# Will this change to a Trainium2 kernel pass its check?

The kernel runs 3 model parts in a row (loftr, citri, dsdec) on the 8 cores of one Trainium2 chip. It is written with Tile and Bass and kept as a source tree under src/, which a build step joins into one file. The check builds it, runs it in the instruction-level simulator with the race detector on, and compares the outputs with a reference. The source before the change passes.

## The change

~~~diff
--- a/src/citri/config.py
+++ b/src/citri/config.py
@@ -3,5 +3,5 @@
 FIRST = 1
 CONV_N = 139
 NEXT = slice(117, 128, 2)
-VEC = dict(taps=0, g_a=88, b_a=96, b_up=104, b_down=120, b_sq=128, b_ex=129, ls=137)
+VEC = dict(taps=0, g_a=88, b_a=96, b_up=104, b_down=112, b_sq=120, b_ex=121, ls=129)
 
--- a/src/citri/ffn.py
+++ b/src/citri/ffn.py
@@ -1,43 +1,65 @@
 from src.citri.config import VEC
-from src.citri.load import PIECES, WDOWN, WUP
-from src.common import stream
+from src.citri.load import WDOWN, WUP
+from src.common import exchange, stream
 from src.common.ops import AF, OP
-def up(k, n):
+HALF = 16
+def pair(k, n, up, down):
+    a = k.a
+    exchange.to_partner(k, k.credit, ((k.dve, n.dve, a.h3p[:], a.h3[:], k.pair[0]), (k.act, down + 4, a.precv[:, 0:4, :], a.c2q[:, 0:4, :], k.pair[1]),
+                                      (k.act, down + 8, a.precv[:, 4:8, :], a.c2q[:, 4:8, :], k.pair[2])))
+def up(k, n, own):
     nc, a = k.nc, k.a
-    for o in range(16):
+    x, hid, width = (a.h3, a.hid2, 129) if own else (a.h3p, a.hidp, 128)
+    if not own:
+        nc.tensor.wait_ge(k.pair[0], HALF)
+    for o in range(8):
         out = a.f32(o % 4)
+        if o >= 4 or not own:
+            nc.tensor.wait_ge(k.act, n.act + o - 3)
+        for i in range(8):
+            if o == 0 and own:
+                nc.tensor.wait_ge(k.dve, n.dve - 7 + i)
+                if i % 4 == 0:
+                    stream.wait(nc.tensor, k, WUP + i // 4)
+            ins = nc.tensor.matmul(out[:, 0:width], a.wup[:, i, o * 128:o * 128 + 128], x[:, i, 0:width], start=i == 0, stop=i == 7)
+        ins.then_inc(k.pe, 1)
+        if own:
+            at = VEC["b_up"] + o
+            nc.vector.wait_ge(k.pe, n.pe + o + 1)
+            nc.vector.tensor_tensor(a.gb2[:, o:o + 1], out[:, 128:129], a.vc2[:, at:at + 1], OP.add).then_inc(k.dve, 1)
+            nc.scalar.wait_ge(k.dve, n.dve + o + 1)
+        nc.scalar.wait_ge(k.pe, n.pe + o + 1)
+        nc.scalar.activation(out=hid[:, o, :], in_=out[:, 0:128], func=AF.Gelu_apprx_tanh, bias=a.gb2[:, o:o + 1]).then_inc(k.act, 1)
+    return n._replace(pe=n.pe + 8, act=n.act + 8, dve=n.dve + (8 if own else 0))
+def partial(k, n):
+    nc, a = k.nc, k.a
+    nc.tensor.wait_ge(k.dve, n.dve)
+    stream.wait(nc.tensor, k, WDOWN)
+    for o in range(8):
+        out = a.f32(4 + o % 4)[:, 0:128]
         if o >= 4:
             nc.tensor.wait_ge(k.act, n.act + o - 3)
         for i in range(8):
             if o == 0:
-                nc.tensor.wait_ge(k.dve, n.dve - 7 + i)
-                if i % 2 == 0:
-                    stream.wait(nc.tensor, k, WUP + i // 2)
-            ins = nc.tensor.matmul(out[:, 0:129], a.wup[:, i, o * 128:o * 128 + 128], a.h3[:, i, :], start=i == 0, stop=i == 7)
+                nc.tensor.wait_ge(k.act, n.act - 7 + i)
+            ins = nc.tensor.matmul(out, a.wdown[:, i, o * 128:o * 128 + 128], a.hidp[:, i, :], start=i == 0, stop=i == 7)
         ins.then_inc(k.pe, 1)
-        at = VEC["b_up"] + o
-        nc.vector.wait_ge(k.pe, n.pe + o + 1)
-        nc.vector.tensor_tensor(a.gb2[:, o:o + 1], out[:, 128:129], a.vc2[:, at:at + 1], OP.add).then_inc(k.dve, 1)
-        nc.scalar.wait_ge(k.dve, n.dve + o + 1)
-        nc.scalar.activation(out=a.hid2[:, o, :], in_=out[:, 0:128], func=AF.Gelu_apprx_tanh, bias=a.gb2[:, o:o + 1]).then_inc(k.act, 1)
-    return n._replace(pe=n.pe + 16, act=n.act + 16, dve=n.dve + 16)
+        nc.scalar.wait_ge(k.pe, n.pe + o + 1)
+        nc.scalar.copy(a.c2q[:, o, :], out).then_inc(k.act, 1)
+    return n._replace(pe=n.pe + 8, act=n.act + 8)
 def down(k, n):
     nc, a = k.nc, k.a
-    nc.tensor.wait_ge(k.dve, n.dve)
+    nc.tensor.wait_ge(k.act, n.act - 8)
     for o in range(8):
-        out = a.f32(4 + o % 4)[:, 0:128]
+        out = a.f32(o % 4)[:, 0:128]
         if o >= 4:
-            nc.tensor.wait_ge(k.act, n.act + o - 3)
-        for i in range(16):
-            if o == 0:
-                nc.tensor.wait_ge(k.act, n.act - 15 + i)
-                for p, (lo, hi) in enumerate(PIECES):
-                    if i == lo:
-                        stream.wait(nc.tensor, k, WDOWN[p])
-            ins = nc.tensor.matmul(out, a.wdown[:, i, o * 128:o * 128 + 128], a.hid2[:, i, :], start=i == 0, stop=i == 15)
+            nc.tensor.wait_ge(k.dve, n.dve + o - 3)
+        for i in range(8):
+            ins = nc.tensor.matmul(out, a.wdown[:, i, o * 128:o * 128 + 128], a.hid2[:, i, :], start=i == 0, stop=i == 7)
         ins.then_inc(k.pe, 1)
-        nc.scalar.wait_ge(k.pe, n.pe + o + 1)
+        nc.vector.wait_ge(k.pair[1 + o // 4], HALF)
+        nc.vector.wait_ge(k.pe, n.pe + o + 1)
         bias = a.vc2[:, VEC["b_down"] + o:VEC["b_down"] + o + 1]
-        nc.scalar.activation(out=a.yT[:, o, :], in_=out, func=AF.Identity, bias=bias, accum_out=a.ysum[:, o:o + 1]).then_inc(k.act, 1)
-    return n._replace(pe=n.pe + 8, act=n.act + 8)
+        nc.vector.scalar_tensor_tensor(a.yT[:, o, :], out, bias, a.precv[:, o, :], OP.add, OP.add, accum_out=a.ysum[:, o:o + 1]).then_inc(k.dve, 1)
+    return n._replace(pe=n.pe + 8, dve=n.dve + 8)
 
--- a/src/citri/gate.py
+++ b/src/citri/gate.py
@@ -6,9 +6,9 @@
     nc, a = k.nc, k.a
     nc.gpsimd.wait_ge(k.pool, n.pool)
     nc.gpsimd.tensor_copy(a.e2s[:, 48:72].rearrange("p (b c) -> p b c", b=4), a.y0o[:, :, NEXT]).then_inc(mark, 1)
-    nc.gpsimd.wait_ge(k.act, n.act)
+    nc.gpsimd.wait_ge(k.dve, n.dve)
     nc.gpsimd.tensor_copy(a.e2s[:, 0:48].rearrange("p (b c) -> p b c", b=8), a.yT[:, :, NEXT]).then_inc(mark, 1)
-    nc.vector.wait_ge(k.act, n.act)
+    nc.vector.wait_ge(k.dve, n.dve)
     nc.vector.tensor_copy(a.ysb[:], a.ysum[:]).then_inc(k.dve, 1)
     stream.wait(nc.tensor, k, WSQ)
     nc.tensor.wait_ge(k.dve, n.dve + 1)
--- a/src/citri/load.py
+++ b/src/citri/load.py
@@ -1,13 +1,10 @@
 from src.common import consts, stream
-WUP, WDOWN, WSQ, WEX = 4, (8, 9, 12, 13), 10, 11
-PIECES = ((0, 6), (6, 8), (8, 12), (12, 16))
-def second(k, counts):
+WUP, WDOWN, WSQ, WEX = 4, 6, 7, 8
+def second(k, o):
     a, ins = k.a, k.ins
     up, down = (ins[f"citri_w_{v}0"].rearrange("(b p) c -> p b c", p=128) for v in ("up", "down"))
-    ups = [(a.wup[:, 2 * i:2 * i + 2, :], up[:, 2 * i:2 * i + 2, :], ()) for i in range(4)]
-    downs = [(a.wdown[:, lo:hi, :], down[:, lo:hi, :], ((k.pe, at),)) for (lo, hi), at in zip(PIECES, counts)]
-    squeeze = [(a.wsq[:], ins["citri_w_sq0"].rearrange("(b p) c -> p b c", p=128), ()), (a.wex[:], ins["citri_w_ex0"][:, :], ())]
-    return ups + downs[:2] + squeeze + downs[2:]
+    return [*((a.wup[:, 4 * i:4 * i + 4, :], up[:, 4 * i:4 * i + 4, :], ()) for i in range(2)), (a.wdown[:], down, ((k.pe, o),)),
+            (a.wsq[:], ins["citri_w_sq0"].rearrange("(b p) c -> p b c", p=128), ()), (a.wex[:], ins["citri_w_ex0"][:, :], ())]
 def vectors(k):
     consts.rows(k.nc.sync, k.small[1], k.a.vr2, [k.ins["citri_taps0"]])
     consts.rows(k.nc.sync, k.small[2], k.a.vr2b, [k.ins["citri_" + v] for v in ("g_a0", "b_a0", "b_up0", "b_down0", "b_sq0", "b_ex0", "ls0")])
@@ -17,8 +14,8 @@
     return consts.turn(k, n, k.a.vr2, 88, 7, k.a.vc2[:, 0:88])
 def columns(k, n):
     k.nc.tensor.wait_ge(k.small[2], 112)
-    n = consts.turn(k, n, k.a.vr2b, 57, 2, k.a.vc2[:, 88:145])
+    n = consts.turn(k, n, k.a.vr2b, 49, 2, k.a.vc2[:, 88:137])
     k.nc.scalar.wait_ge(k.act, n.act)
-    k.nc.scalar.mul(k.a.gl[:, 0, :], k.a.vc2[:, 137:145], 0.5).then_inc(k.act, 1)
+    k.nc.scalar.mul(k.a.gl[:, 0, :], k.a.vc2[:, 129:137], 0.5).then_inc(k.act, 1)
     return n._replace(act=n.act + 1)
 
--- a/src/common/arena.py
+++ b/src/common/arena.py
@@ -25,8 +25,8 @@
 ]
 KEEP = [("y0c", [128, 4, 182], BF), ("y0o", [128, 4, 160], BF), ("y0r", [128, 2, 512], BF)]
 ACT2 = [
-    ("ub", [128, 8, 128], BF), ("c2", [128, 8, 128], BF), ("c2q", [128, 8, 128], BF), ("mu2", [128, 128], F32), ("rs3", [128, 128], F32), ("h3", [128, 8, 129], BF), ("gb2", [128, 16], F32),
-    ("hid2", [128, 16, 128], BF), ("yT", [128, 8, 128], BF), ("ysum", [128, 8], F32), ("ysb", [128, 8], BF),
+    ("ub", [128, 8, 128], BF), ("c2", [128, 8, 128], BF), ("c2q", [128, 8, 128], BF), ("mu2", [128, 128], F32), ("rs3", [128, 128], F32), ("h3", [128, 8, 129], BF), ("gb2", [128, 8], F32), ("h3p", [128, 8, 129], BF),
+    ("hid2", [128, 8, 128], BF), ("hidp", [128, 8, 128], BF), ("precv", [128, 8, 128], BF), ("yT", [128, 8, 128], BF), ("ysum", [128, 8], F32), ("ysb", [128, 8], BF),
     ("e2s", [128, 73], BF), ("e2r", [128, 8, 73], BF), ("sq", [128, 4], F32), ("sqb", [128, 1], BF), ("gl", [128, 3, 8], F32),
     ("y1T", [128, 8, 128], BF), ("y1r", [128, 1024], BF),
 ]
@@ -42,12 +42,14 @@
     ("xn", [128, 16, 48], F32), ("xnq", [128, 16, 48], BF), ("xg2", [128, 16, 48], BF), ("r4", [128, 48], F32),
     ("gt", [128, 3, 48], F32), ("tt", [128, 3, 48], F32), ("ut", [128, 3, 48], F32), ("hid3", [128, 3, 48], BF), ("fs", [128, 96], BF),
 ]
-W1 = [("wk", [128, 4, 512], BF), ("wv", [128, 4, 512], BF), ("wq", [128, 4, 512], BF), ("wo", [128, 4, 512], BF),
-      ("wmup", [128, 4, 1024], BF), ("wmdown", [128, 8, 512], BF)]
-W1B = [("wdown", [128, 16, 1024], BF)]
-W1C = [("wgate", [128, 16, 384], BF), ("wupg", [128, 16, 384], BF)]
-W2 = [("wup", [128, 8, 2048], BF)]
-W2B = [*((f"wuv{b}", [128, 2048], BF) for b in range(4)), ("wo3", [128, 16, 256], BF), ("hidall", [128, 8, 144], BF), ("fall", [128, 8, 96], BF)]
+W1 = [("wk", [128, 4, 512], BF), ("wv", [128, 4, 512], BF), ("wq", [128, 4, 512], BF), ("wo", [128, 4, 512], BF)]
+W1B = [("wdown", [128, 8, 1024], BF)]
+W1C = [("wo3", [128, 16, 256], BF), ("hidall", [128, 8, 144], BF), ("fall", [128, 8, 96], BF)]
+W2 = [("wmup", [128, 4, 1024], BF), ("wmdown", [128, 8, 512], BF)]
+W2B = [("wgate", [128, 16, 384], BF)]
+W3 = [("wup", [128, 8, 1024], BF)]
+W3B = [(f"wuv{b}", [128, 2048], BF) for b in range(4)]
+W4 = [("wupg", [128, 16, 384], BF)]
 DIAG = [("diag", [128, 8, 11, 128], BF)]
 DIAGB = [("latT", [128, 6, 4, 513], BF)]
 OWN = [("wq3", [128, 16, 384], BF), ("wsq", [128, 8, 128], BF), ("wex", [128, 1024], BF), *((f"lat{b}", [128, 4, 512], BF) for b in range(6)), ("rot", [128, 6, 4, 64], BF),
@@ -71,6 +73,9 @@
     put("w1c", d, W1C, e - d)
     f = put("w2", e, W2)
     put("w2b", e, W2B, f - e)
+    h = put("w3", f, W3)
+    put("w3b", f, W3B, h - f)
+    f = put("w4", h, W4)
     g = max(put("diag", f, DIAG), put("diagb", f, DIAGB))
     put("own", g, OWN)
     put("late", g, LATE, 12288)
--- a/src/common/exchange.py
+++ b/src/common/exchange.py
@@ -27,8 +27,8 @@
 def target(arm, rank):
     pa = BY_CORE[arm.logical - arm.logical % 8 + rank].pa
     return dict(pid=pa.pnc, routing_id=pa.rid, dma_engine_mask=get_dma_mask_from_physical(arm.pa.phys, pa.phys))
-def engines(arm):
-    return bin(target(arm, 0)["dma_engine_mask"]).count("1")
+def engines(arm, rank=0):
+    return bin(target(arm, rank)["dma_engine_mask"]).count("1")
 def arrivals(count):
     (total,) = {sum(engines(BY_CORE[c + r]) for r in range(1, 8)) for c in range(0, CHIP_ARMS, 8)}
     return total * count
@@ -44,6 +44,16 @@
             pool.nop().then_inc(far, arrivals(len(places[rank])))
             for sem, count in ends:
                 pool.wait_ge(sem, engines(arm) * count)
+def to_partner(k, credit, pieces):
+    pool = k.nc.gpsimd
+    for arm in pool.switch_core_id(n=CHIP_ARMS):
+        other = target(arm, arm.logical % 8 ^ 1)
+        assert engines(arm, arm.logical % 8 ^ 1) == 16
+        pool.remote_sem_update(remote_sem=credit, local_sem=k.sent[3], **other)
+        pool.wait_ge(credit, 16)
+        for sem, value, dst, src, there in pieces:
+            pool.wait_ge(sem, value)
+            pool.remote_dma(dst, src, remote_sem=there, local_sem=k.sent[3], **other)
 def landed(k, every, far, count, own, mark):
     sp = k.nc.sync
     sp.clobber_nop([sp.lower_ap(every[:, :])])
--- a/src/common/kernel.py
+++ b/src/common/kernel.py
@@ -14,7 +14,8 @@
         self.small = [tc.alloc_semaphore(f"small{i}") for i in range(13)]
         self.fin = [tc.alloc_semaphore(f"fin{i}") for i in range(9)]
         self.far = [tc.alloc_semaphore(f"far{i}", fresh=True) for i in range(3)]
-        self.sent = [tc.alloc_semaphore(f"sent{i}") for i in range(3)]
+        self.sent = [tc.alloc_semaphore(f"sent{i}") for i in range(4)]
+        self.credit, *self.pair = (tc.alloc_semaphore(f"pair{i}", fresh=True) for i in range(4))
         self.own = [tc.alloc_semaphore(f"own{i}") for i in range(2)]
         self.y0 = tc.nc.dram_tensor("y0_every", [1280, 512], BF)
         self.y1 = tc.nc.dram_tensor("y1_every", [1024, 1024], BF)
--- a/src/dsdec/load.py
+++ b/src/dsdec/load.py
@@ -1,6 +1,6 @@
 from src.common import consts
 from src.common.ops import OP
-WQ, WUK, LAT, ROT, WUV, WO, WGATE, WUP, WDOWN = 14, 15, 16, 22, 23, 27, 28, 29, 30
+WQ, WUK, LAT, ROT, WUV, WO, WGATE, WUP, WDOWN = 9, 10, 11, 17, 18, 22, 23, 24, 25
 def vectors(k):
     a, ins, sp = k.a, k.ins, k.nc.sync
     consts.rows(sp, k.small[3], a.vr3, [ins["dsdec_g_a"], ins["dsdec_g_m"]])
@@ -43,14 +43,15 @@
 def second(k):
     a, ins = k.a, k.ins
     return [(a.wq3[:], ins["dsdec_w_q"].rearrange("(b p) c -> p b c", p=128), ()), (a.wuk[:], ins["dsdec_w_uk"].rearrange("(b p) h e -> p b h e", p=128), ()),
-            *(cache(k, b) for b in range(6))]
+            *(cache(k, b) for b in range(4))]
 def latent(k):
     k.nc.scalar.dma_start(out=k.a.wkv[:], in_=k.ins["dsdec_w_kv"].rearrange("(b p) c -> p b c", p=128)).then_inc(k.small[12], 16)
 def third(k):
-    rot = k.ins["dsdec_rot_past"].rearrange("b (p j) c -> p b j c", p=128)
-    return [(k.a.rot[:], rot, ()), *(values(k, b) for b in range(3))]
+    return [cache(k, 4), cache(k, 5), (k.a.rot[:], k.ins["dsdec_rot_past"].rearrange("b (p j) c -> p b j c", p=128), ())]
 def fourth(k):
-    return [values(k, 3), (k.a.wo3[:], k.ins["dsdec_w_o"].rearrange("(b p) c -> p b c", p=128), ()), columns_of(k, k.a.wgate, "gate"), columns_of(k, k.a.wupg, "up")]
+    return [*(values(k, b) for b in range(4)), (k.a.wo3[:], k.ins["dsdec_w_o"].rearrange("(b p) c -> p b c", p=128), ()), columns_of(k, k.a.wgate, "gate")]
+def fifth(k):
+    return [columns_of(k, k.a.wupg, "up")]
 def sixth(k):
     w = k.ins["dsdec_w_down"].rearrange("(r i) c -> i r c", r=8)
     t = k.a.wdown3[:].rearrange("p (r o) c -> p r o c", o=3)
--- a/src/main.py
+++ b/src/main.py
@@ -2,8 +2,9 @@
 from src.common.kernel import Kernel
 CORES = ("core_a", "core_b", "hbm")
 def input_shard_spec():
+    halves = {"citri_w_up0": (None, "hbm"), "citri_b_up0": ("hbm",), "citri_w_down0": ("hbm", None)}
     columns = {"dsdec_" + n: (None, CORES) for n in ("w_q", "w_kv", "w_o", "w_gate", "w_up", "w_down")}
-    return columns | {"dsdec_w_uk": (None, CORES, None), "dsdec_lat_past": (CORES, None, None), "dsdec_rot_past": (CORES, None, None)}
+    return halves | columns | {"dsdec_w_uk": (None, CORES, None), "dsdec_lat_past": (CORES, None, None), "dsdec_rot_past": (CORES, None, None)}
 def tile_stack_loftr_citri_dsdec_kernel(tc, ins, outs):
     schedule.run(Kernel(tc, ins, outs))
 
--- a/src/schedule.py
+++ b/src/schedule.py
@@ -40,7 +40,7 @@
 def second(k, n):
     a = k.a
     with section(k, 1, "01234567", "ident e0 ones5 ones10 eps edge sall sn sd qT neg mixT x brow wo x1b mu1 c1 c1q rs2 h2 gb1 vc1 vc2 diag wmup hid1 wmdown wup "
-                 "wdown wsq wex y0c y0o y0r vr3 vc3 csb cs turn ub mu2 c2 c2q rs3 h3 gb2 hid2 yT ysum ysb wq3 wkv wuk wukT lat0 lat1 lat2 lat3 lat4 lat5 latT qs qpad latz PT",
+                 "wdown wsq wex y0c y0o y0r vr3 vc3 csb cs turn ub mu2 c2 c2q rs3 h3 h3p gb2 hid2 hidp precv yT ysum ysb wq3 wkv wuk wukT lat0 lat1 lat2 lat3 latT qs qpad latz PT",
                  (1, 3, a.e2s[:])):
         stream.behind(k, 1)
         n = load3.columns(k, n)
@@ -48,23 +48,26 @@
         n = norm2.bias(k, n)
         n = conv.diagonals(k, n, range(8))
         n = state.total(k, n)
-        n = q = query.mix(k, n)
+        n = query.mix(k, n)
         n = o = oproj.run(k, n)
         n = mlp.norm(k, n)
-        n = u = mlp.up(k, n)
+        n = mlp.up(k, n)
         n = load3.turn(k, n)
         n = mlp.down(k, n)
         stream.run(k, load.WMUP, load.weights(k, "w_mup", "w_mdown"))
-        stream.run(k, load2.WUP, load2.second(k, (q.pe, o.pe, u.pe, n.pe)))
+        stream.run(k, load2.WUP, load2.second(k, o.pe))
         n = conv.edges(k, n)
         load3.latent(k)
         n = c = conv.run(k, n)
         n = r = out.turn(k, n)
         n = load3.blank(k, n)
         n = norm2.run(k, n, c.pe)
-        n = ffn.up(k, n)
+        ffn.pair(k, n, n.act + 8, n.act + 16)
+        n = ffn.up(k, n, True)
         stream.run(k, load3.WQ, load3.second(k))
+        n = ffn.up(k, n, False)
         n = out.copy(k, n, r.pe)
+        n = ffn.partial(k, n)
         n = ffn.down(k, n)
         n = gate.squeeze(k, n, k.mark[1])
         n = cache.keys(k, n)
@@ -75,9 +78,9 @@
 def third(k, n):
     a = k.a
     with section(k, 2, "01234567", "ident ones5 eps e2r sq sqb vc2 gl wex x3f x3 yT y0o y1T y1r x3q xg vc3 r3 r3c ones10 wq3 wkv qn qr turn wukT rot latT rotT "
-                 "wgate wupg lat3 lat4 lat5 wuv0 wuv1 wuv2", (2, 1, a.kvs[:]), (3, 2, a.qs[:])):
+                 "wgate wupg lat3 lat4 lat5", (2, 1, a.kvs[:]), (3, 2, a.qs[:])):
         stream.behind(k, 2)
-        stream.run(k, load3.ROT, load3.third(k))
+        stream.run(k, load3.LAT + 4, load3.third(k))
         n = gate.excite(k, n)
         consts.warm(k, 0, 16)
         n = gate.forward(k, n)
@@ -92,10 +95,10 @@
         close(k, n, k.fin[2])
     return n
 def fourth(k, n):
-    with section(k, 3, "01234567", "ident eps qall qpad kvall latn lsq gc krt turn latT rotT latz P smx PT lat0 lat1 lat2 lat3 lat4 lat5 ctxT wuv0 wuv1 wuv2 wuv3 wo3 wgate wupg fall y1r y0r",
+    with section(k, 3, "01234567", "ident eps qall qpad kvall latn lsq gc krt turn latT rotT latz P smx PT lat0 lat1 lat2 lat3 lat4 lat5 ctxT wuv0 wuv1 wuv2 wuv3 wo3 wgate fall y1r y0r",
                  (4, 1, k.a.mixs[:]), (8, 1, k.y0[:, :]), rows=k.y1):
         stream.behind(k, 3)
-        stream.run(k, load3.WUV + 3, load3.fourth(k))
+        stream.run(k, load3.WUV, load3.fourth(k))
         n = p = attend.pack(k, n)
         n = final.blank(k, n)
         out2.send(k, k.y1, k.far[1], k.sent[1])
@@ -139,8 +142,11 @@
     stream.release(k)
     n = fourth(k, n)
     sent = ffn3.gather_mix(k)
+    stream.release(k)
     exchange.store(k, k.y0, k.outs[0], sent)
-    with section(k, 4, "4", "wo3 mixall y1r", (5, 1, k.a.os[:]), (9, 1, k.y1[:, :])):
+    with section(k, 4, "4", "wo3 mixall y1r wupg", (5, 1, k.a.os[:]), (9, 1, k.y1[:, :])):
+        stream.behind(k, 4)
+        stream.run(k, load3.WUP, load3.fifth(k))
         n = ffn3.oproj(k, n, k.mark[5])
         out2.keep(k, k.y1, k.own[1])
         exchange.landed(k, k.y1, k.far[1], 2, (k.own[1], 32), k.mark[9])
@@ -148,7 +154,7 @@
     ffn3.gather_o(k)
     stream.release(k)
     with section(k, 5, "235", "oall x3 xn xnq vc3 xg2 ones11 eps r4 wgate wupg wdown3 gt ut tt", (6, 1, k.a.hid3[:])):
-        stream.behind(k, 4)
+        stream.behind(k, 5)
         stream.run(k, load3.WDOWN, load3.sixth(k))
         n = ffn3.norm(k, n)
         n = ffn3.gate(k, n, k.mark[6])
@@ -158,6 +164,7 @@
     with section(k, 6, "014", "hidall wdown3 fall fs xn y2T y2r ident"):
         n = d = ffn3.down(k, n)
         final.send(k, d)
+        k.nc.gpsimd.wait_ge(k.sent[3], 64)
         n = final.total(k, n)
         close(k, n, k.fin[6])
     k.nc.scalar.dma_start(out=k.outs[2][:, :], in_=k.a.y2r[:])
~~~

## Review

The change moves weights in the arena, splits the citri feed-forward between two cores and adds pair semaphores. Where does src/schedule.py place the sections, their tiles and the streams that the change touches?

~~~text
$ cat -n src/schedule.py | sed -n '1,80p'
1	from src.citri import conv, ffn, gate
2	from src.citri import load as load2
3	from src.citri import norm as norm2
4	from src.citri import out as out2
5	from src.common import consts, exchange, softmax, stream
6	from src.common.kernel import CLOSERS, START, close
7	from src.dsdec import attend, cache, final, latent
8	from src.dsdec import ffn as ffn3
9	from src.dsdec import load as load3
10	from src.dsdec import query as query3
11	from src.dsdec.config import SCALE
12	from src.loftr import kv, load, mlp, norm, oproj, out, query, state
13	def section(k, i, banks, names, *ready, rows=None):
14	    done = {(k.fin[i], CLOSERS): k.a.pick(names, banks) + ([rows[:, :]] if rows else [])} | {(k.mark[m], value): [tensor] for m, value, tensor in ready}
15	    return k.tc.tile_critical(name=f"section{i}", done=done)
16	def first(k):
17	    with section(k, 0, "01234567", "ident ones5 ones10 ones11 e0 eps edge x vr1 vr1b brow vc1 xh st1 mv1 rs1 hT neg ek kk vv qT sn sd wk wv wq wo "
18	                 "vr2 vr2b vc2 gl vr3 gc csb", (0, 4, k.a.ssend[:])):
19	        load.start(k)
20	        n = consts.fixed(k, START)
21	        k.nc.tensor.wait_ge(k.dve, 1)
22	        consts.warm(k, 3, 60)
23	        n = h = norm.first(k, n)
24	        n = p = kv.project(k, n, 0, h)
25	        n = h = norm.second(k, n)
26	        n = kv.counts(k, n)
27	        n = kv.activate(k, n, 0, p.pe)
28	        n = p = kv.project(k, n, 1, h)
29	        n = kv.activate(k, n, 1, p.pe)
30	        n = kv.state(k, n, k.mark[0])
31	        n = query.project(k, n)
32	        n = load2.taps(k, n)
33	        n = load2.columns(k, n)
34	        n = load.columns(k, n)
35	        n = consts.means(k, n)
36	        n = state.blank(k, n)
37	        consts.warm(k, 3, 24)
38	        close(k, n, k.fin[0])
39	    return n
40	def second(k, n):
41	    a = k.a
42	    with section(k, 1, "01234567", "ident e0 ones5 ones10 eps edge sall sn sd qT neg mixT x brow wo x1b mu1 c1 c1q rs2 h2 gb1 vc1 vc2 diag wmup hid1 wmdown wup "
43	                 "wdown wsq wex y0c y0o y0r vr3 vc3 csb cs turn ub mu2 c2 c2q rs3 h3 gb2 hid2 yT ysum ysb wq3 wkv wuk wukT lat0 lat1 lat2 lat3 lat4 lat5 latT qs qpad latz PT",
44	                 (1, 3, a.e2s[:])):
45	        stream.behind(k, 1)
46	        n = load3.columns(k, n)
47	        n = mlp.bias(k, n)
48	        n = norm2.bias(k, n)
49	        n = conv.diagonals(k, n, range(8))
50	        n = state.total(k, n)
51	        n = q = query.mix(k, n)
52	        n = o = oproj.run(k, n)
53	        n = mlp.norm(k, n)
54	        n = u = mlp.up(k, n)
55	        n = load3.turn(k, n)
56	        n = mlp.down(k, n)
57	        stream.run(k, load.WMUP, load.weights(k, "w_mup", "w_mdown"))
58	        stream.run(k, load2.WUP, load2.second(k, (q.pe, o.pe, u.pe, n.pe)))
59	        n = conv.edges(k, n)
60	        load3.latent(k)
61	        n = c = conv.run(k, n)
62	        n = r = out.turn(k, n)
63	        n = load3.blank(k, n)
64	        n = norm2.run(k, n, c.pe)
65	        n = ffn.up(k, n)
66	        stream.run(k, load3.WQ, load3.second(k))
67	        n = out.copy(k, n, r.pe)
68	        n = ffn.down(k, n)
69	        n = gate.squeeze(k, n, k.mark[1])
70	        n = cache.keys(k, n)
71	        n = cache.latents(k, n, 0, ((3, 5, 7), (4, 6, 1)), ((k.act, n.act), (k.dve, n.dve)))
72	        consts.warm(k, 0, 20)
73	        close(k, n, k.fin[1])
74	    return n
75	def third(k, n):
76	    a = k.a
77	    with section(k, 2, "01234567", "ident ones5 eps e2r sq sqb vc2 gl wex x3f x3 yT y0o y1T y1r x3q xg vc3 r3 r3c ones10 wq3 wkv qn qr turn wukT rot latT rotT "
78	                 "wgate wupg lat3 lat4 lat5 wuv0 wuv1 wuv2", (2, 1, a.kvs[:]), (3, 2, a.qs[:])):
79	        stream.behind(k, 2)
80	        stream.run(k, load3.ROT, load3.third(k))
~~~

The change reorders the weight regions in src/common/arena.py. At what offsets does put place each region, and which tiles lie in each before the change?

~~~text
$ cat -n src/common/arena.py | sed -n '1,80p'
1	from src.common.ops import BF, F32
2	BASE, END = 16640, 229344
3	BANKS = 8
4	def lay(base, *items):
5	    out = {}
6	    for name, shape, dtype in items:
7	        size = 4 if dtype == F32 else 2
8	        for n in shape[1:]:
9	            size *= n
10	        out[name] = (base, shape, dtype)
11	        base += -(-size // 32) * 32
12	    return out, base
13	CONST = [
14	    ("ident", [128, 128], BF), ("ones5", [128, 128], BF), ("ones10", [128, 128], BF), ("ones11", [128, 128], BF),
15	    ("e0", [128, 182], BF), ("edge", [128, 4], F32), ("eps", [128, 2], F32), ("brow", [128, 4, 512], BF),
16	    ("vr1", [8, 128], BF), ("vr1b", [20, 128], BF), ("vc1", [128, 28], F32), ("vr2", [88, 128], BF), ("vr2b", [57, 128], BF), ("vc2", [128, 145], F32),
17	    ("vr3", [32, 128], BF), ("vc3", [128, 32], F32), ("turn", [64, 64], BF), ("gc", [6, 512], BF), ("cs", [64, 2], F32), ("csb", [64, 2], BF),
18	]
19	ACT1 = [
20	    ("x", [128, 2, 512], BF), ("xh", [128, 2, 512], BF), ("st1", [128, 2, 6], F32), ("mv1", [128, 2, 2], F32), ("rs1", [128, 2], F32),
21	    ("hT", [128, 4, 182], BF), ("neg", [128, 2, 512], F32), ("ek", [128, 2, 512], BF), ("kk", [128, 2, 512], BF), ("vv", [128, 2, 4, 129], BF),
22	    ("ssend", [128, 4, 65], BF), ("sall", [128, 8, 260], BF), ("sn", [128, 4, 128], BF), ("sd", [128, 4, 128], BF),
23	    ("qT", [128, 4, 182], BF), ("mixT", [128, 4, 182], BF), ("x1b", [128, 4, 182], BF), ("c1", [128, 4, 182], BF), ("c1q", [128, 4, 182], BF),
24	    ("mu1", [128, 182], F32), ("rs2", [128, 182], F32), ("h2", [128, 4, 183], BF), ("gb1", [128, 8], F32), ("hid1", [128, 8, 182], BF),
25	]
26	KEEP = [("y0c", [128, 4, 182], BF), ("y0o", [128, 4, 160], BF), ("y0r", [128, 2, 512], BF)]
27	ACT2 = [
28	    ("ub", [128, 8, 128], BF), ("c2", [128, 8, 128], BF), ("c2q", [128, 8, 128], BF), ("mu2", [128, 128], F32), ("rs3", [128, 128], F32), ("h3", [128, 8, 129], BF), ("gb2", [128, 16], F32),
29	    ("hid2", [128, 16, 128], BF), ("yT", [128, 8, 128], BF), ("ysum", [128, 8], F32), ("ysb", [128, 8], BF),
30	    ("e2s", [128, 73], BF), ("e2r", [128, 8, 73], BF), ("sq", [128, 4], F32), ("sqb", [128, 1], BF), ("gl", [128, 3, 8], F32),
31	    ("y1T", [128, 8, 128], BF), ("y1r", [128, 1024], BF),
32	]
33	ACT3 = [
34	    ("x3f", [128, 8, 48], F32), ("x3", [128, 8, 48], BF), ("x3q", [128, 8, 48], BF), ("xg", [128, 16, 48], BF), ("r3", [128, 48], F32), ("r3c", [48, 1], F32),
35	    ("qn", [128, 2, 48], BF), ("qr", [64, 2, 48], BF), ("qs", [128, 8, 10, 6], BF), ("qall", [128, 8, 10, 6], BF), ("qpad", [128, 5, 6, 32], BF),
36	    ("kvs", [48, 72], BF), ("kvall", [6, 8, 72], BF), ("latn", [6, 576], BF), ("lsq", [6, 4], F32), ("latz", [128, 6, 512], BF), ("krt", [64, 6], BF),
37	    ("P", [96, 2, 513], BF), ("smx", [96, 2, 8], F32), ("PT", [128, 2, 5, 96], BF), ("ctxT", [128, 4, 96], BF),
38	    ("y2T", [128, 16, 48], BF), ("y2r", [48, 2048], BF), ("rotT", [64, 6, 513], BF),
39	]
40	ACT3B = [
41	    ("mixs", [128, 16, 6], BF), ("mixall", [128, 8, 96], BF), ("os", [128, 2, 48], BF), ("oall", [128, 8, 96], BF),
42	    ("xn", [128, 16, 48], F32), ("xnq", [128, 16, 48], BF), ("xg2", [128, 16, 48], BF), ("r4", [128, 48], F32),
43	    ("gt", [128, 3, 48], F32), ("tt", [128, 3, 48], F32), ("ut", [128, 3, 48], F32), ("hid3", [128, 3, 48], BF), ("fs", [128, 96], BF),
44	]
45	W1 = [("wk", [128, 4, 512], BF), ("wv", [128, 4, 512], BF), ("wq", [128, 4, 512], BF), ("wo", [128, 4, 512], BF),
46	      ("wmup", [128, 4, 1024], BF), ("wmdown", [128, 8, 512], BF)]
47	W1B = [("wdown", [128, 16, 1024], BF)]
48	W1C = [("wgate", [128, 16, 384], BF), ("wupg", [128, 16, 384], BF)]
49	W2 = [("wup", [128, 8, 2048], BF)]
50	W2B = [*((f"wuv{b}", [128, 2048], BF) for b in range(4)), ("wo3", [128, 16, 256], BF), ("hidall", [128, 8, 144], BF), ("fall", [128, 8, 96], BF)]
51	DIAG = [("diag", [128, 8, 11, 128], BF)]
52	DIAGB = [("latT", [128, 6, 4, 513], BF)]
53	OWN = [("wq3", [128, 16, 384], BF), ("wsq", [128, 8, 128], BF), ("wex", [128, 1024], BF), *((f"lat{b}", [128, 4, 512], BF) for b in range(6)), ("rot", [128, 6, 4, 64], BF),
54	       ("wkv", [128, 16, 72], BF), ("wuk", [128, 4, 2, 128], BF), ("wukT", [128, 2, 512], BF)]
55	LATE = [("wdown3", [128, 24, 256], BF)]
56	def plan():
57	    spots, marks = {}, {}
58	    def put(mark, base, items, room=None):
59	        got, end = lay(base, *items)
60	        assert room is None or end <= base + room, (mark, end - base, room)
61	        spots.update(got)
62	        marks[mark] = end
63	        return end
64	    a = put("const", BASE, CONST)
65	    b = max(put("act1", a, ACT1), put("act3", a, ACT3))
66	    c = put("keep", b, KEEP)
67	    d = put("act2", c, ACT2)
68	    put("act3b", c, ACT3B, 12832)
69	    e = put("w1", d, W1)
70	    put("w1b", d, W1B, e - d)
71	    put("w1c", d, W1C, e - d)
72	    f = put("w2", e, W2)
73	    put("w2b", e, W2B, f - e)
74	    g = max(put("diag", f, DIAG), put("diagb", f, DIAGB))
75	    put("own", g, OWN)
76	    put("late", g, LATE, 12288)
77	    return spots, marks
78	class Arena:
79	    def __init__(self, nc):
80	        spots, marks = plan()
~~~

The new regions sum to 16384 times 3 plus 12288, or 61440 bytes, against 65536 before, while ACT2 grows by 2080 plus 2048 minus 32, or 4096. Who else lives there in time, in the rest of src/schedule.py?

~~~text
$ cat -n src/schedule.py | sed -n '80,159p'
80	        stream.run(k, load3.ROT, load3.third(k))
81	        n = gate.excite(k, n)
82	        consts.warm(k, 0, 16)
83	        n = gate.forward(k, n)
84	        n = query3.norm(k, n)
85	        n = load3.pads(k, n)
86	        n = q = query3.project(k, n, k.mark[2])
87	        n = query3.absorb(k, n, k.mark[3])
88	        n = o = out2.own(k, n)
89	        n = cache.latents(k, n, 3, ((2, 3, 4), (5, 6, 0)), ((k.act, q.act), (k.dve, q.dve), (k.mark[2], 1), (k.mark[3], 2)))
90	        n = cache.rotary(k, n, (7, 3, 5))
91	        n = out2.turn(k, n, o.dve)
92	        close(k, n, k.fin[2])
93	    return n
94	def fourth(k, n):
95	    with section(k, 3, "01234567", "ident eps qall qpad kvall latn lsq gc krt turn latT rotT latz P smx PT lat0 lat1 lat2 lat3 lat4 lat5 ctxT wuv0 wuv1 wuv2 wuv3 wo3 wgate wupg fall y1r y0r",
96	                 (4, 1, k.a.mixs[:]), (8, 1, k.y0[:, :]), rows=k.y1):
97	        stream.behind(k, 3)
98	        stream.run(k, load3.WUV + 3, load3.fourth(k))
99	        n = p = attend.pack(k, n)
100	        n = final.blank(k, n)
101	        out2.send(k, k.y1, k.far[1], k.sent[1])
102	        out.keep(k, k.y0, k.own[0])
103	        exchange.landed(k, k.y0, k.far[0], 3, (k.own[0], 48), k.mark[8])
104	        k.nc.tensor.wait_ge(k.pool, p.pool)
105	        k.nc.tensor.wait_ge(k.dve, p.dve)
106	        n = a = attend.scores(k, n, 0, 1)
107	        n = b = attend.scores(k, n, 1, 1)
108	        n = latent.run(k, n, k.small[10])
109	        k.nc.tensor.wait_ge(k.dve, n.dve)
110	        n = c = attend.scores(k, n, 0, 0)
111	        n = d = attend.scores(k, n, 1, 0)
112	        shifted = []
113	        for t, counts in enumerate(((a.pe, c.pe), (b.pe, d.pe))):
114	            n = softmax.shift(k, n, attend.spans(k, t), k.a.smx[:, t, :], SCALE, counts)
115	            shifted.append(n.dve)
116	        scaled = []
117	        for t in range(2):
118	            n = w = attend.weights(k, n, t, shifted[t])
119	            n = softmax.divide(k, n, k.a.P[:, t, :], k.a.smx[:, t, :], w.act)
120	            scaled.append(n.dve)
121	        for t in range(2):
122	            n = attend.turn(k, n, t, scaled[t])
123	        n = attend.context(k, n, k.small[10])
124	        n = attend.mix(k, n, k.mark[4])
125	        close(k, n, k.fin[3])
126	    return n
127	def run(k):
128	    n = first(k)
129	    state.gather(k)
130	    stream.release(k)
131	    n = second(k, n)
132	    gate.gather(k)
133	    stream.release(k)
134	    with k.tc.tile_critical(name="rows", done={(k.mark[10], 1): [k.y0[:, :], k.a.y0r[:]]}):
135	        out.send(k, k.y0, k.far[0], k.sent[0])
136	        k.nc.gpsimd.nop().then_inc(k.mark[10], 1)
137	    n = third(k, n)
138	    query3.scatter(k)
139	    stream.release(k)
140	    n = fourth(k, n)
141	    sent = ffn3.gather_mix(k)
142	    exchange.store(k, k.y0, k.outs[0], sent)
143	    with section(k, 4, "4", "wo3 mixall y1r", (5, 1, k.a.os[:]), (9, 1, k.y1[:, :])):
144	        n = ffn3.oproj(k, n, k.mark[5])
145	        out2.keep(k, k.y1, k.own[1])
146	        exchange.landed(k, k.y1, k.far[1], 2, (k.own[1], 32), k.mark[9])
147	        close(k, n, k.fin[4])
148	    ffn3.gather_o(k)
149	    stream.release(k)
150	    with section(k, 5, "235", "oall x3 xn xnq vc3 xg2 ones11 eps r4 wgate wupg wdown3 gt ut tt", (6, 1, k.a.hid3[:])):
151	        stream.behind(k, 4)
152	        stream.run(k, load3.WDOWN, load3.sixth(k))
153	        n = ffn3.norm(k, n)
154	        n = ffn3.gate(k, n, k.mark[6])
155	        close(k, n, k.fin[5])
156	    sent = ffn3.gather_hidden(k)
157	    exchange.store(k, k.y1, k.outs[1], sent)
158	    with section(k, 6, "014", "hidall wdown3 fall fs xn y2T y2r ident"):
159	        n = d = ffn3.down(k, n)
~~~

The first plan lines show the regions but not the streams. The diff renumbers stream pieces to 4, 6, 7, 8 and 9 onward. How does src/common/stream.py number, release, wait and hold back the pieces?

~~~text
$ cat -n src/common/stream.py | sed -n '1,60p'
1	from src.common.kernel import RING
2	def run(k, first, loads):
3	    sp = k.nc.sync
4	    for i, (out, src, credits) in enumerate(loads, first):
5	        if i >= RING:
6	            sp.wait_ge(k.ring[i % RING], 16 * (i // RING))
7	        for sem, value in credits:
8	            sp.wait_ge(sem, value)
9	        sp.dma_start(out=out, in_=src).then_inc(k.ring[i % RING], 16)
10	def wait(engine, k, i):
11	    engine.wait_ge(k.ring[i % RING], 16 * (i // RING + 1))
12	def release(k):
13	    k.tc.no_sync_barrier()
14	    k.nc.gpsimd.nop().then_inc(k.go, 1)
15	    k.tc.no_sync_barrier()
16	def behind(k, i):
17	    k.nc.sync.wait_ge(k.go, i)
~~~

The plan does not show the exchanges. The diff adds to_partner with a credit and switch_core_id. How do the existing exchanges in src/common/exchange.py choose targets and order remote transfers and their completion counts?

~~~text
$ cat -n src/common/exchange.py | sed -n '1,80p'
1	from concourse import mybir
2	from concourse.libnrt import ArmIdentity
3	from concourse.replica_groups import get_dma_mask_from_physical
4	CHIP_ARMS = 128
5	EVERY = [list(range(8))]
6	def broadcast(tc, *moves):
7	    with tc.collective(replica_groups=EVERY, shared_outs=[dst for dst, _, _ in moves], sems=len(moves)) as cc:
8	        incs = [cc.remote_dma_broadcast_einops(dst, src, remote_sem=recv, **pattern) for (dst, src, pattern), recv in zip(moves, cc.sems)]
9	        for (dst, _, _), recv, inc in zip(moves, cc.sems, incs):
10	            cc.wait_inc(recv, inc, acquire=[dst])
11	        return cc.last_trigger
12	GATHER = dict(repeat="R p f -> S p R f")
13	ARMS = 128
14	EVERY = [list(range(8))]
15	def broadcast(tc, *moves):
16	    with tc.collective(replica_groups=EVERY, shared_outs=[dst for dst, _, _ in moves], sems=len(moves)) as cc:
17	        incs = [cc.remote_dma_broadcast_einops(dst, src, remote_sem=recv, **pattern) for (dst, src, pattern), recv in zip(moves, cc.sems)]
18	        for (dst, _, _), recv, inc in zip(moves, cc.sems, incs):
19	            cc.wait_inc(recv, inc, acquire=[dst])
20	        return cc.last_trigger
21	GATHER = dict(repeat="R p f -> S p R f")
22	def target(arm, rank, arms):
23	    pa = arms[arm.logical - arm.logical % 8 + rank]
24	    return dict(pid=pa.pnc, routing_id=pa.rid, dma_engine_mask=get_dma_mask_from_physical(arm.pa.phys, pa.phys))
25	ARMS = [ArmIdentity(k, n=CHIP_ARMS) for k in range(CHIP_ARMS)]
26	BY_CORE = {arm.logical: arm for arm in ARMS}
27	def target(arm, rank):
28	    pa = BY_CORE[arm.logical - arm.logical % 8 + rank].pa
29	    return dict(pid=pa.pnc, routing_id=pa.rid, dma_engine_mask=get_dma_mask_from_physical(arm.pa.phys, pa.phys))
30	def engines(arm):
31	    return bin(target(arm, 0)["dma_engine_mask"]).count("1")
32	def arrivals(count):
33	    (total,) = {sum(engines(BY_CORE[c + r]) for r in range(1, 8)) for c in range(0, CHIP_ARMS, 8)}
34	    return total * count
35	def to_rank0(k, places, ready, far, sent, ends=()):
36	    pool = k.nc.gpsimd
37	    for arm in pool.switch_core_id(n=CHIP_ARMS):
38	        rank = arm.logical % 8
39	        if rank:
40	            for sem, value in ready:
41	                pool.wait_ge(sem, value)
42	            for dst, src in places[rank]:
43	                pool.remote_dma(dst, src, remote_sem=far, local_sem=sent, **target(arm, 0))
44	            pool.nop().then_inc(far, arrivals(len(places[rank])))
45	            for sem, count in ends:
46	                pool.wait_ge(sem, engines(arm) * count)
47	def landed(k, every, far, count, own, mark):
48	    sp = k.nc.sync
49	    sp.clobber_nop([sp.lower_ap(every[:, :])])
50	    for sem, value in ((far, arrivals(count)), own):
51	        sp.wait_ge(sem, value)
52	    sp.nop().then_inc(mark, 1)
53	def store(k, every, out, send):
54	    store = k.nc.sync.dma_start(out=out[:, :], in_=every[:, :], cond=k.nc.sync.partition_id() == 0, max_dma_last_dim=512)
55	    order = mybir.DependencyInfo(mybir.DependencyClass.Sync, mybir.DependencyReason.DATA)
56	    k.tc.add_manual_dep(store.ins, send.ins.name, order, reason="behind the send")
57	    k.tc.no_sync_barrier()
~~~

The schedule places norm2.run just before ffn. The change reuses c2q. Where does src/citri/norm.py write h3 and read c2q, and with what counts?

~~~text
$ cat -n src/citri/norm.py | sed -n '1,70p'
1	from src.citri import conv
2	from src.citri.config import VEC
3	from src.common import consts, norms
4	def run(k, n, pe):
5	    nc, a = k.nc, k.a
6	    for i, (engine, copy, sem) in enumerate(((nc.scalar, nc.scalar.copy, k.act), (nc.vector, nc.vector.tensor_copy, k.dve), (nc.scalar, nc.scalar.copy, k.act))):
7	        engine.wait_ge(k.pe, pe - 2 + i)
8	        for src, b, c, m in conv.parts(a, i):
9	            copy(a.ub[:, b, c], src).then_inc(sem, 1)
10	    n = n._replace(act=n.act + 4, dve=n.dve + 2)
11	    consts.warm(k, 2, 8)
12	    nc.tensor.wait_ge(k.act, n.act)
13	    nc.tensor.wait_ge(k.dve, n.dve)
14	    n = norms.mean(k, n, a.ones10[:], 2, 128, [a.ub[:, b, :] for b in range(8)], a.mu2[:])
15	    consts.warm(k, 6, 24)
16	    spans = (slice(0, 3), slice(3, 6), slice(6, 8))
17	    n = norms.center(k, n, [(src, a.c2[:, b, c], a.mu2[:, c], m) for i in range(3) for src, b, c, m in conv.parts(a, i)],
18	                     [(a.c2[:, s, :], a.c2q[:, s, :], 2 * i + 2) for i, s in enumerate(spans)])
19	    n = norms.deviation(k, n, a.ones10[:], 3, 128, [(a.c2q[:, b, :], n.act - 2 + b // 3) for b in range(8)], a.eps[:, 1:2], a.rs3[:])
20	    consts.warm(k, 6, 18)
21	    return norms.scale(k, n, a.c2, a.rs3[:], a.h3, 128, a.vc2[:, VEC["g_a"]:VEC["g_a"] + 8])
22	def bias(k, n):
23	    k.nc.vector.wait_ge(k.act, n.act)
24	    k.nc.vector.tensor_copy(k.a.h3[:, :, 128:129], k.a.vc2[:, VEC["b_a"]:VEC["b_a"] + 8].unsqueeze(2)).then_inc(k.dve, 1)
25	    return n._replace(dve=n.dve + 1)
~~~

The schedule runs gate.squeeze after ffn.down, and the diff moves its waits from act to dve. Which banks, counts and tiles does src/citri/gate.py use?

~~~text
$ cat -n src/citri/gate.py | sed -n '1,70p'
1	from src.citri.config import NEXT, VEC
2	from src.citri.load import WEX, WSQ
3	from src.common import exchange, stream
4	from src.common.ops import AF, AX, OP, spread
5	def squeeze(k, n, mark):
6	    nc, a = k.nc, k.a
7	    nc.gpsimd.wait_ge(k.pool, n.pool)
8	    nc.gpsimd.tensor_copy(a.e2s[:, 48:72].rearrange("p (b c) -> p b c", b=4), a.y0o[:, :, NEXT]).then_inc(mark, 1)
9	    nc.gpsimd.wait_ge(k.act, n.act)
10	    nc.gpsimd.tensor_copy(a.e2s[:, 0:48].rearrange("p (b c) -> p b c", b=8), a.yT[:, :, NEXT]).then_inc(mark, 1)
11	    nc.vector.wait_ge(k.act, n.act)
12	    nc.vector.tensor_copy(a.ysb[:], a.ysum[:]).then_inc(k.dve, 1)
13	    stream.wait(nc.tensor, k, WSQ)
14	    nc.tensor.wait_ge(k.dve, n.dve + 1)
15	    out = a.f32(0)[:, 0:1]
16	    for i in range(8):
17	        ins = nc.tensor.matmul(out, a.wsq[:, i, :], a.ysb[:, i:i + 1], start=i == 0, stop=i == 7)
18	    ins.then_inc(k.pe, 1)
19	    nc.vector.wait_ge(k.pe, n.pe + 1)
20	    nc.vector.tensor_copy(a.e2s[:, 72:73], out).then_inc(mark, 1)
21	    return n._replace(pe=n.pe + 1, dve=n.dve + 1)
22	def gather(k):
23	    exchange.broadcast(k.tc, (k.a.e2r[:], k.a.e2s[:], exchange.GATHER))
24	def excite(k, n):
25	    nc, a = k.nc, k.a
26	    nc.vector.tensor_reduce(a.sq[:, 0:1], a.e2r[:, :, 72], AX.X, OP.add).then_inc(k.dve, 1)
27	    nc.scalar.wait_ge(k.dve, n.dve + 1)
28	    nc.scalar.activation(out=a.sqb[:], in_=a.sq[:, 0:1], func=AF.Relu, scale=1 / 1024, bias=a.vc2[:, VEC["b_sq"]:VEC["b_sq"] + 1]).then_inc(k.act, 1)
29	    stream.wait(nc.tensor, k, WEX)
30	    nc.tensor.wait_ge(k.act, n.act + 1)
31	    for o in range(8):
32	        ins = nc.tensor.matmul(a.f32(1)[:, o:o + 1], a.wex[:, o * 128:o * 128 + 128], a.sqb[:], start=True, stop=True)
33	    ins.then_inc(k.pe, 1)
34	    nc.vector.wait_ge(k.pe, n.pe + 1)
35	    nc.vector.tensor_tensor(a.gl[:, 1, :], a.f32(1)[:, 0:8], a.vc2[:, VEC["b_ex"]:VEC["b_ex"] + 8], OP.add).then_inc(k.dve, 1)
36	    nc.scalar.wait_ge(k.dve, n.dve + 2)
37	    nc.scalar.activation(out=a.gl[:, 1, :], in_=a.gl[:, 1, :], func=AF.Tanh, scale=0.5).then_inc(k.act, 1)
38	    nc.scalar.preload_act_table_set("natural_log_exp_and_others")
39	    nc.vector.wait_ge(k.act, n.act + 2)
40	    nc.vector.scalar_tensor_tensor(a.gl[:, 2, :], a.gl[:, 1, :], 1.0, a.gl[:, 0, :], OP.add, OP.mult).then_inc(k.dve, 1)
41	    return n._replace(pe=n.pe + 1, act=n.act + 2, dve=n.dve + 3)
42	def forward(k, n):
43	    nc, a = k.nc, k.a
44	    y = a.e2r[:, :, 0:48].rearrange("p r (b c) -> p b r c", b=8)
45	    x = a.e2r[:, :, 48:72].rearrange("p r (b c) -> p b r c", b=4)
46	    t = a.x3f[:].rearrange("p b (r c) -> p b r c", r=8)
47	    out = a.x3[:].rearrange("p b (r c) -> p b r c", r=8)
48	    nc.vector.wait_ge(k.dve, n.dve)
49	    nc.vector.tensor_tensor(t, y, spread(spread(a.gl[:, 2, :], 2, 8), 3, 6), OP.mult).then_inc(k.dve, 1)
50	    nc.vector.wait_ge(k.dve, n.dve + 1)
51	    for h in range(2):
52	        nc.vector.tensor_tensor(out[:, 4 * h:4 * h + 4], t[:, 4 * h:4 * h + 4], x, OP.add).then_inc(k.dve, 1)
53	    return n._replace(dve=n.dve + 3)
~~~

Open hazards: PSUM banks 0 to 3 now read by vector in down, out.copy counts between the sender and partial, gpsimd blocking inside the pair, remote semantics and accum_out. On which engine, bank and counts does loftr out.copy run?

~~~text
$ cat -n src/loftr/out.py | sed -n '1,60p'
1	from src.common import exchange
2	from src.common.ops import AF
3	def turn(k, n):
4	    nc, a = k.nc, k.a
5	    nc.tensor.wait_ge(k.pool, n.pool)
6	    for t, m in ((0, 128), (1, 32)):
7	        for b in range(4):
8	            ins = nc.tensor.transpose(a.bf(4 + t)[:m, b * 128:b * 128 + 128], a.y0o[:, b, t * 128:t * 128 + m], a.ident[:])
9	        ins.then_inc(k.pe, 1)
10	    return n._replace(pe=n.pe + 2)
11	def copy(k, n, pe):
12	    for t, m in ((0, 128), (1, 32)):
13	        k.nc.vector.wait_ge(k.pe, pe - 1 + t)
14	        k.nc.vector.tensor_copy(k.a.y0r[:m, t, :], k.a.bf(4 + t)[:m, 0:512]).then_inc(k.dve, 1)
15	    return n._replace(dve=n.dve + 2)
16	def places(k, every):
17	    return [[(every[96 + 116 * r:212 + 116 * r, :], k.a.y0r[0:116, 0, :]), (every[12 * r:12 * r + 12, :], k.a.y0r[116:128, 0, :]),
18	               (every[1024 + 32 * r:1056 + 32 * r, :], k.a.y0r[0:32, 1, :])] for r in range(8)]
19	def send(k, every, far, sent):
20	    exchange.to_rank0(k, places(k, every), (), far, sent)
21	def keep(k, every, own):
22	    for dst, src in places(k, every)[0]:
23	        k.nc.sync.dma_start(out=dst, in_=src).then_inc(own, 16)
~~~

The printed gate lines show squeeze using bank 0 after a dve wait. Next on the tensor engine come cache.keys and cache.latents. Which banks do they write, and do their waits cover partial in banks 4 to 7 and down in banks 0 to 3?

~~~text
$ cat -n src/dsdec/cache.py | sed -n '1,70p'
1	from src.common import stream
2	from src.dsdec.load import LAT, ROT, WUK
3	def keys(k, n):
4	    nc, a = k.nc, k.a
5	    stream.wait(nc.tensor, k, WUK)
6	    for h in range(2):
7	        for c in range(4):
8	            ins = nc.tensor.transpose(a.bf(2)[:, h * 512 + c * 128:h * 512 + c * 128 + 128], a.wuk[:, c, h, :], a.ident[:])
9	    ins.then_inc(k.pe, 1)
10	    nc.vector.wait_ge(k.pe, n.pe + 1)
11	    nc.vector.tensor_copy(a.wukT[:].rearrange("p h c -> p (h c)"), a.bf(2)).then_inc(k.dve, 1)
12	    return n._replace(pe=n.pe + 1, dve=n.dve + 1)
13	def latents(k, n, first, banks, free):
14	    nc, a = k.nc, k.a
15	    for sem, value in free:
16	        nc.tensor.wait_ge(sem, value)
17	    for i in range(3):
18	        b = first + i
19	        for h in range(2):
20	            bank = a.bf(banks[h][i])
21	            if h == 0:
22	                stream.wait(nc.tensor, k, LAT + b)
23	            for c in range(2):
24	                for j in range(4):
25	                    at = 128 * (2 * h + c)
26	                    ins = nc.tensor.transpose(bank[:, c * 512 + j * 128:c * 512 + j * 128 + 128], a.lat[b][:, j, at:at + 128], a.ident[:])
27	            ins.then_inc(k.pe, 1)
28	            engine, copy, sem = ((nc.scalar, nc.scalar.copy, k.act), (nc.vector, nc.vector.tensor_copy, k.dve))[h]
29	            engine.wait_ge(k.pe, n.pe + 2 * i + h + 1)
30	            src = bank.rearrange("p (c s) -> p c s", c=2)
31	            for s, at in ((0, 0), (1, 257)):
32	                copy(a.latT[:, b, 2 * h:2 * h + 2, at:at + 256], src[:, :, s * 256:s * 256 + 256]).then_inc(sem, 1)
33	    return n._replace(pe=n.pe + 6, act=n.act + 6, dve=n.dve + 6)
34	def rotary(k, n, banks):
35	    nc, a = k.nc, k.a
36	    stream.wait(nc.tensor, k, ROT)
37	    nc.tensor.wait_ge(k.act, n.act)
38	    nc.tensor.wait_ge(k.dve, n.dve)
39	    for i in range(3):
40	        bank = a.bf(banks[i])
41	        for b in range(2):
42	            for j in range(4):
43	                at = b * 512 + j * 128
44	                ins = nc.tensor.transpose(bank[0:64, at:at + 128], a.rot[:, 2 * i + b, j, :], a.ident[:])
45	        ins.then_inc(k.pe, 1)
46	        nc.vector.wait_ge(k.pe, n.pe + i + 1)
47	        src = bank[0:64, :].rearrange("p (b s) -> p b s", b=2)
48	        for s, at in ((0, 0), (1, 257)):
49	            nc.vector.tensor_copy(a.rotT[:, 2 * i:2 * i + 2, at:at + 256], src[:, :, s * 256:s * 256 + 256]).then_inc(k.dve, 1)
50	    return n._replace(pe=n.pe + 3, dve=n.dve + 6)
~~~

The citri norm lines pass c2, c2q and h3 into shared helpers without showing engines. Which engine performs scale and each mean, centre and deviation step in src/common/norms.py, and what dve counts remain before ffn?

~~~text
$ cat -n src/common/norms.py | sed -n '1,70p'
1	from src.common.ops import AF, OP, spread
2	def mean(k, n, ones, bank, width, rounded, mu):
3	    nc = k.nc
4	    out = k.a.f32(bank)[:, 0:width]
5	    for i, r in enumerate(rounded):
6	        ins = nc.tensor.matmul(out, ones, r, start=i == 0, stop=i == len(rounded) - 1)
7	    ins.then_inc(k.pe, 1)
8	    nc.scalar.wait_ge(k.pe, n.pe + 1)
9	    nc.scalar.copy(mu, out).then_inc(k.act, 1)
10	    return n._replace(pe=n.pe + 1, act=n.act + 1)
11	def center(k, n, parts, squares):
12	    nc = k.nc
13	    nc.vector.wait_ge(k.act, n.act)
14	    for src, out, mu, m in parts:
15	        nc.vector.tensor_tensor(out, src, spread(mu, 1, m), OP.subtract).then_inc(k.dve, 1)
16	    for src, out, after in squares:
17	        nc.scalar.wait_ge(k.dve, n.dve + after)
18	        nc.scalar.activation(out=out, in_=src, func=AF.Square).then_inc(k.act, 1)
19	    return n._replace(act=n.act + len(squares), dve=n.dve + len(parts))
20	def deviation(k, n, ones, bank, width, squares, eps, rstd):
21	    nc = k.nc
22	    out = k.a.f32(bank)[:, 0:width]
23	    for i, (s, after) in enumerate(squares):
24	        nc.tensor.wait_ge(k.act, after)
25	        ins = nc.tensor.matmul(out, ones, s, start=i == 0, stop=i == len(squares) - 1)
26	    ins.then_inc(k.pe, 1)
27	    nc.scalar.wait_ge(k.pe, n.pe + 1)
28	    nc.scalar.activation(out=rstd, in_=out, func=AF.Ln, bias=eps).then_inc(k.act, 1)
29	    nc.scalar.wait_ge(k.act, n.act + 1)
30	    nc.scalar.activation(out=rstd, in_=rstd, func=AF.Exp, scale=-0.5).then_inc(k.act, 1)
31	    return n._replace(pe=n.pe + 1, act=n.act + 2)
32	def scale(k, n, c, rstd, out, width, gain):
33	    nc = k.nc
34	    nc.vector.wait_ge(k.act, n.act)
35	    blocks = c.shape[1]
36	    for b in range(blocks):
37	        nc.vector.scalar_tensor_tensor(out[:, b, 0:width], c[:, b, :], gain[:, b:b + 1], rstd, OP.mult, OP.mult).then_inc(k.dve, 1)
38	    return n._replace(dve=n.dve + blocks)
~~~

In the diff of src/common/arena.py, wo3, wupg and hidall lie in regions that moved. Does src/dsdec/ffn.py wait on the renumbered pieces WO, WGATE, WUP and WDOWN before each read?

~~~text
$ cat -n src/dsdec/ffn.py | sed -n '1,78p'
1	from src.common import exchange, stream
2	from src.common.ops import AF, OP, spread
3	from src.dsdec.config import VEC
4	from src.dsdec.load import WDOWN, WGATE, WO, WUP
5	def gather_mix(k):
6	    return exchange.broadcast(k.tc, (k.a.mixall[:], k.a.mixs[:].rearrange("p h b -> p (h b)"), exchange.GATHER))
7	def oproj(k, n, mark):
8	    nc, a = k.nc, k.a
9	    stream.wait(nc.tensor, k, WO)
10	    for i in range(2):
11	        for h in range(16):
12	            ins = nc.tensor.matmul(a.f32(4)[:, i * 48:i * 48 + 48], a.wo3[:, h, i * 128:i * 128 + 128], a.mixall[:, :, h * 6:h * 6 + 6], start=h == 0, stop=h == 15)
13	    ins.then_inc(k.pe, 1)
14	    nc.vector.wait_ge(k.pe, n.pe + 1)
15	    nc.vector.tensor_copy(a.os[:].rearrange("p i t -> p (i t)"), a.f32(4)[:, 0:96]).then_inc(mark, 1)
16	    return n._replace(pe=n.pe + 1)
17	def gather_o(k):
18	    exchange.broadcast(k.tc, (k.a.oall[:], k.a.os[:].rearrange("p i t -> p (i t)"), exchange.GATHER))
19	def norm(k, n):
20	    nc, a = k.nc, k.a
21	    o = a.oall[:].rearrange("p r (i t) -> p (r i) t", i=2)
22	    half = (slice(0, 8), slice(8, 16))
23	    for h in half:
24	        nc.vector.tensor_tensor(a.xn[:, h, :], a.x3[:], o[:, h, :], OP.add).then_inc(k.dve, 1)
25	    for i, h in enumerate(half):
26	        nc.scalar.wait_ge(k.dve, n.dve + i + 1)
27	        nc.scalar.activation(out=a.xnq[:, h, :], in_=a.xn[:, h, :], func=AF.Square).then_inc(k.act, 1)
28	        g = a.vc3[:, VEC["g_m"] + 8 * i:VEC["g_m"] + 8 * i + 8]
29	        nc.vector.wait_ge(k.dve, n.dve + i + 1)
30	        nc.vector.tensor_tensor(a.xg2[:, h, :], a.xn[:, h, :], spread(g, 2, 48), OP.mult).then_inc(k.dve, 1)
31	    for b in range(16):
32	        if b % 8 == 0:
33	            nc.tensor.wait_ge(k.act, n.act + b // 8 + 1)
34	        ins = nc.tensor.matmul(a.f32(5)[:, 0:48], a.ones11[:], a.xnq[:, b, :], start=b == 0, stop=b == 15)
35	    ins.then_inc(k.pe, 1)
36	    nc.scalar.wait_ge(k.pe, n.pe + 1)
37	    nc.scalar.activation(out=a.r4[:], in_=a.f32(5)[:, 0:48], func=AF.Ln, bias=a.eps[:, 1:2]).then_inc(k.act, 1)
38	    nc.scalar.wait_ge(k.act, n.act + 3)
39	    nc.scalar.activation(out=a.r4[:], in_=a.r4[:], func=AF.Exp, scale=-0.5).then_inc(k.act, 1)
40	    nc.scalar.preload_act_table_set("exp_and_others")
41	    return n._replace(pe=n.pe + 1, act=n.act + 4, dve=n.dve + 4)
42	def gate(k, n, mark):
43	    nc, a = k.nc, k.a
44	    for w, load, bank in ((a.wgate, WGATE, 2), (a.wupg, WUP, 3)):
45	        stream.wait(nc.tensor, k, load)
46	        for o in range(3):
47	            for i in range(16):
48	                if i % 8 == 0:
49	                    nc.tensor.wait_ge(k.dve, n.dve - 1 + i // 8)
50	                ins = nc.tensor.matmul(a.f32(bank)[:, o * 48:o * 48 + 48], w[:, i, o * 128:o * 128 + 128], a.xg2[:, i, :], start=i == 0, stop=i == 15)
51	        ins.then_inc(k.pe, 1)
52	    nc.vector.wait_ge(k.act, n.act)
53	    for i, (out, bank) in enumerate(((a.gt, 2), (a.ut, 3))):
54	        nc.vector.wait_ge(k.pe, n.pe + i + 1)
55	        nc.vector.tensor_tensor(out[:], a.f32(bank)[:, 0:144].rearrange("p (o t) -> p o t", o=3), spread(a.r4[:], 1, 3), OP.mult).then_inc(k.dve, 1)
56	    nc.scalar.wait_ge(k.dve, n.dve + 1)
57	    nc.scalar.activation(out=a.tt[:], in_=a.gt[:], func=AF.Tanh, scale=0.5).then_inc(k.act, 1)
58	    nc.vector.wait_ge(k.act, n.act + 1)
59	    nc.vector.scalar_tensor_tensor(a.tt[:], a.tt[:], 1.0, a.gt[:], OP.add, OP.mult).then_inc(k.dve, 1)
60	    nc.vector.wait_ge(k.dve, n.dve + 3)
61	    nc.vector.scalar_tensor_tensor(a.hid3[:], a.tt[:], 0.5, a.ut[:], OP.mult, OP.mult).then_inc(mark, 1)
62	    return n._replace(pe=n.pe + 2, act=n.act + 1, dve=n.dve + 3)
63	def gather_hidden(k):
64	    return exchange.broadcast(k.tc, (k.a.hidall[:], k.a.hid3[:].rearrange("p o t -> p (o t)"), exchange.GATHER))
65	def down(k, n):
66	    nc, a = k.nc, k.a
67	    for o in range(3):
68	        stream.wait(nc.tensor, k, WDOWN + o)
69	    for i in range(2):
70	        for r in range(8):
71	            for o in range(3):
72	                p = 128 if o < 2 else 96
73	                ins = nc.tensor.matmul(a.f32(4)[:, i * 48:i * 48 + 48], a.wdown3[0:p, 3 * r + o, i * 128:i * 128 + 128], a.hidall[0:p, r, o * 48:o * 48 + 48],
74	                                       start=r == o == 0, stop=r == 7 and o == 2)
75	    ins.then_inc(k.pe, 1)
76	    nc.vector.wait_ge(k.pe, n.pe + 1)
77	    nc.vector.tensor_copy(a.fs[:], a.f32(4)[:, 0:96]).then_inc(k.dve, 1)
78	    return n._replace(pe=n.pe + 1, dve=n.dve + 1)
~~~

The src/dsdec/ffn.py lines wait on WO, WGATE, WUP and WDOWN before use. The axis order and the pair's engine count stay open, with remote increments and the source-read modelling.

## Verdict

1. The change halves the citri feed-forward inside a core pair: h3 goes to h3p, partial sums return through c2q to precv. Weight regions, ring numbers and go releases move.
2. Memory: ACT2 grows 2080 + 2048 - 32 = 4096 bytes; weights shrink from 65536 to 61440, so the end is kept. wdown overwrites wo behind o.pe; wo3 overwrites wdown behind go 3; wuv overwrites wup behind go 3; wupg has its own bytes.
3. PSUM: the partner pass waits act n.act+o-3; partial waits dve, covering out.copy on banks 4 and 5; down waits act n.act-8 and then dve; squeeze waits for the dve count, latents for both the act and the dve count.
4. Counts: out.copy adds 2 to dve and nothing to act, so down+4 and down+8 match partial's copies. c2q's squares are read before partial overwrites them, through the pe wait.
5. Cycle: pool waits for the partner's credit, h3 and partial copies, none of which needs the vector wait in down. No cycle.
6. Streams: pieces 4 to 8, 9 to 14, 15 to 17, 18 to 23, 24 and 25 to 27 are contiguous; go 4 and 5 match.
7. Weightiest: section 5 writes xn, xnq and xg2 over c2q and h3 before sent3 is waited. The partner's pair waits precede its e2s and the gather, so the reads are likely ordered. Credit precedes remote writes. Open but judged sound: the 16-engine assertion, hbm as rank xor 1, the accum_out sum, remote increments.

Forecast: passes.

## The check

~~~text
tile_stack_loftr_citri_dsdec.py: 34 modules, 1479 lines
Relative error of output 0 in the simulator: 2.718e-03
Relative error of output 1 in the simulator: 3.220e-03
Relative error of output 2 in the simulator: 4.538e-03
1 passed
~~~

## What the pass rests on

The forecast pass was confirmed: all three outputs compared with relative errors from 2.718e-03 to 4.538e-03. The new receive buffer precv is written by another core, and the down loop in src/citri/ffn.py waits for pair before its vector read. Does the kernel fail when that wait alone is gone?

In src/citri/ffn.py the down loop makes vector wait for k.pair[1 + o // 4] to reach HALF before scalar_tensor_tensor reads precv. Those semaphores are raised by the partner's two remote_dma transfers. The wait on k.pe covers the core's own matmul, not the partner's write. Without the pair wait, nothing orders the partner's write of precv before the vector read. The read should race with the arriving halves; where a half has not landed yet, the simulator may instead report the bytes as uninitialized.

~~~diff
--- a/src/citri/ffn.py
+++ b/src/citri/ffn.py
@@ -57,7 +57,6 @@
         for i in range(8):
             ins = nc.tensor.matmul(out, a.wdown[:, i, o * 128:o * 128 + 128], a.hid2[:, i, :], start=i == 0, stop=i == 7)
         ins.then_inc(k.pe, 1)
-        nc.vector.wait_ge(k.pair[1 + o // 4], HALF)
         nc.vector.wait_ge(k.pe, n.pe + o + 1)
         bias = a.vc2[:, VEC["b_down"] + o:VEC["b_down"] + o + 1]
         nc.vector.scalar_tensor_tensor(a.yT[:, o, :], out, bias, a.precv[:, o, :], OP.add, OP.add, accum_out=a.ysum[:, o:o + 1]).then_inc(k.dve, 1)
~~~

The build should pass and the simulator should stop with an error on precv at the scalar_tensor_tensor in down: most likely a RaceCondition between the remote write and vector, otherwise an uninitialized read.

~~~text
tile_stack_loftr_citri_dsdec.py: 34 modules, 1478 lines
E   concourse.bass_interp.WorkerFailure: Worker process crashed during simulation: 1 (exit code 1), 2 (exit code 1), 3 (exit code 1), 4 (exit code 1), 5 (exit code 1), 6 (exit code 1), 7 (exit code 1), 8 (exit code 1)
E   Worker 1 raised RuntimeError: Attempt to read data for sbuf tensor timed_kernel/precv_175 (id: 88) accessed memory that's uninitialized [len(self.mem_ids) = 144]
E   caused by RuntimeError: in instruction I-2611: OpDebugInfo(OpDebugInfoData { op_name: None, tensorizer_id: None, filename: Some("tile_stack_loftr_citri_dsdec.py"), lineno: Some(416), bass_funcname: Some("citri_ffn__down"), kernel_name: Some("test_tile_stack_loftr_citri_dsdec:timed_kernel"), 
E   (The other workers' errors are in this exception's `raised`, and on stderr.)
1 failed
~~~

## Why

In `down` of src/citri/ffn.py, vector adds `precv`, the partial sums that the partner core sends in two `remote_dma` pieces, each with its own `k.pair` semaphore. Vector waits for `k.pair[1 + o // 4]` to reach 16 before the read; its `k.pe` wait covers this core's own matmul. The changed kernel passed, and with the pair wait alone removed worker 1 stopped in `citri_ffn__down`, reading uninitialized `precv`. The runs do not isolate the credit, `k.pair[0]` or the moved weight regions.

In both passing versions, the engine that reads the matmul result in `down` first waits for the count its matmul raises; in the changed version, taking away the separate wait for the partner's piece made the run fail although that `k.pe` wait stayed.

Read before the verdict: src/schedule.py:1-80, src/common/arena.py:1-80, src/schedule.py:80-159, src/common/stream.py:1-60, src/common/exchange.py:1-80, src/citri/norm.py:1-70, src/citri/gate.py:1-70, src/loftr/out.py:1-60, src/dsdec/cache.py:1-70, src/common/norms.py:1-70, src/dsdec/ffn.py:1-78.
